# Will this change to a Trainium2 kernel pass its check?

The kernel runs 4 model parts in a row (aimv2, gmlpb, mamba370, rnnt) on the 8 cores of one Trainium2 chip. It is written with Tile and Bass and kept as a source tree under src/, which a build step joins into one file. The check builds it, runs it in the instruction-level simulator with the race detector on, and compares the outputs with a reference. The source before the change passes.

## The change

~~~diff
--- a/src/common/stream.py
+++ b/src/common/stream.py
@@ -1,13 +1,20 @@
-from src.common.arena import RING, SLOT, SLOTS
+from src.common.arena import RING, SLOT
 from src.common.lanes import Lane
 from src.common.section import finished
+PIECE, WINDOW = 256 * 1024, 3
+def pieces(out, src):
+    if len(out.shape) != 3 or out.shape[0] != 128:
+        return [(out, src)]
+    n = out.shape[1]
+    step = max(1, PIECE // (2 * 128 * out.shape[2]))
+    return [(out[:, i:min(i + step, n), :], src[:, i:min(i + step, n), :]) for i in range(0, n, step)]
 class Stream:
     def __init__(self, k, loads, slots):
         self.k, self.loads, self.next = k, loads, 0
-        self.lane = [Lane(k.tc, f"slot{s}") for s in range(SLOTS + 1)]
+        self.lane = [Lane(k.tc, f"load{i}") for i in range(WINDOW)]
         self.slot = {load[0]: s for load, s in zip(loads, slots, strict=True)}
         self.holder, self.freed = {}, set()
-        self.credit, self.arrival = {}, {}
+        self.credit, self.arrival, self.turn = {}, {}, 0
         k.lanes += self.lane
         k.loose |= set(self.lane)
     def restart(self):
@@ -26,19 +33,22 @@
         k = self.k
         while upto not in self.holder.values() or self.holder[self.slot[upto]] != upto:
             name, _, parts = self.loads[self.next]
-            t, lane = self.take(k.nc.sync), self.lane[self.slot[name]]
-            for where, src in parts(k):
-                lane.dma(k.nc.sync.dma_start(out=t[where], in_=src))
-            self.arrival[name] = lane.n
-            finished(k, name, (lane, lane.n))
+            t, at = self.take(k.nc.sync), {}
+            for where, whole in parts(k):
+                for out, src in pieces(t[where], whole):
+                    lane = self.lane[self.turn % WINDOW]
+                    self.turn += 1
+                    lane.hold(k.nc.sync)
+                    at[lane] = lane.dma(k.nc.sync.dma_start(out=out, in_=src))
+            self.arrival[name] = tuple(at.items())
+            finished(k, name, *self.arrival[name])
     def ready(self, engine, *names):
         for name in names:
-            if name in self.arrival:
-                self.lane[self.slot[name]].hold(engine, self.arrival[name])
+            for lane, count in self.arrival.get(name, ()):
+                lane.hold(engine, count)
     def release(self, name, lane, count, last=True, also=()):
         s = self.slot[name]
-        arrived = [(self.lane[s], self.arrival[name])] if name in self.arrival else []
-        finished(self.k, name, *arrived, (lane, count), *also)
+        finished(self.k, name, *self.arrival.get(name, ()), (lane, count), *also)
         if last:
             self.credit[s] = ((lane, count), *also)
             self.freed.add(name)
--- a/src/schedule.py
+++ b/src/schedule.py
@@ -11,14 +11,14 @@
 from src.rnnt.last import last
 from src.rnnt import loads as rnnt_loads
 LOADS = [*gmlpb_loads.POSITION, *aimv2_loads.FIRST, *mamba_loads.W_IN, *aimv2_loads.DOWN[0],
-         *gmlpb_loads.W_IN, gmlpb_loads.W_OUT[0], aimv2_loads.DOWN[1][0], gmlpb_loads.W_OUT[1], aimv2_loads.DOWN[1][1], mamba_loads.W_OUT[2], aimv2_loads.DOWN[1][2],
+         *gmlpb_loads.W_IN, gmlpb_loads.W_OUT[0], aimv2_loads.DOWN[1][0], gmlpb_loads.W_OUT[1], mamba_loads.W_OUT[2], *aimv2_loads.DOWN[1][1:],
          *mamba_loads.W_OUT[:2], *rnnt_loads.GATES[2:], *rnnt_loads.GATES[:2], *rnnt_loads.DENSE]
 SLOT = [*range(14), 1,
         0, 2, 3,
         4, 5, 6,
         7, 0, 2, 14,
-        8, 10, 9,
-        0, 11, 13, 12,
+        8, 10,
+        0, 9, 11, 13, 12,
         2, 7, 1, 14,
         10, 3, 13, 12, 0]
 def run(k):
~~~

## Review

The diff replaces one lane per slot by three rotating lanes and reorders the loads and slots. The first hunk in src/common/stream.py leads to the old file: how do take, restart, ready and release order a load after the readers of its slot?

~~~text
$ cat -n src/common/stream.py | sed -n '1,60p'
1	from src.common.arena import RING, SLOT, SLOTS
2	from src.common.lanes import Lane
3	from src.common.section import finished
4	class Stream:
5	    def __init__(self, k, loads, slots):
6	        self.k, self.loads, self.next = k, loads, 0
7	        self.lane = [Lane(k.tc, f"slot{s}") for s in range(SLOTS + 1)]
8	        self.slot = {load[0]: s for load, s in zip(loads, slots, strict=True)}
9	        self.holder, self.freed = {}, set()
10	        self.credit, self.arrival = {}, {}
11	        k.lanes += self.lane
12	        k.loose |= set(self.lane)
13	    def restart(self):
14	        self.credit, self.arrival = {}, {}
15	    def take(self, engine):
16	        name, shape, _ = self.loads[self.next]
17	        s = self.slot[name]
18	        old = self.holder.get(s)
19	        assert old is None or old in self.freed, f"{name} would overwrite {old}, which is still in use"
20	        for lane, count in self.credit.pop(s, ()):
21	            lane.hold(engine, count)
22	        self.holder[s] = name
23	        self.next += 1
24	        return self.k.place(name, RING + SLOT * s, shape)
25	    def issue(self, upto):
26	        k = self.k
27	        while upto not in self.holder.values() or self.holder[self.slot[upto]] != upto:
28	            name, _, parts = self.loads[self.next]
29	            t, lane = self.take(k.nc.sync), self.lane[self.slot[name]]
30	            for where, src in parts(k):
31	                lane.dma(k.nc.sync.dma_start(out=t[where], in_=src))
32	            self.arrival[name] = lane.n
33	            finished(k, name, (lane, lane.n))
34	    def ready(self, engine, *names):
35	        for name in names:
36	            if name in self.arrival:
37	                self.lane[self.slot[name]].hold(engine, self.arrival[name])
38	    def release(self, name, lane, count, last=True, also=()):
39	        s = self.slot[name]
40	        arrived = [(self.lane[s], self.arrival[name])] if name in self.arrival else []
41	        finished(self.k, name, *arrived, (lane, count), *also)
42	        if last:
43	            self.credit[s] = ((lane, count), *also)
44	            self.freed.add(name)
~~~

The old file answers: take holds on the credit that release stored, then issue sends the pieces on the lane of the slot. The new issue calls Lane.hold with no count and uses the value that Lane.dma returns. The import of Lane leads to src/common/lanes.py: what does hold wait for by default, what does dma return, and who increments?

~~~text
$ cat -n src/common/lanes.py | sed -n '1,60p'
1	class Lane:
2	    def __init__(self, tc, name):
3	        self.sem, self.n, self.seen = tc.alloc_semaphore(name), 0, {}
4	    def restart(self):
5	        self.n, self.seen = 0, {}
6	    def __call__(self, inst, by=1):
7	        inst.then_inc(self.sem, by)
8	        self.n += by
9	        return self.n
10	    def dma(self, inst):
11	        return self(inst, 16)
12	    def hold(self, engine, count=None):
13	        count = self.n if count is None else count
14	        if count > self.seen.get(engine.engine, 0):
15	            engine.wait_ge(self.sem, count)
16	            self.seen[engine.engine] = count
17	class Ring:
18	    def __init__(self, items):
19	        self.items, self.turn = list(items), -1
20	        self.credit = [None] * len(self.items)
21	    def take(self, *engines):
22	        self.turn += 1
23	        credit = self.credit[self.turn % len(self.items)]
24	        for lane, count in credit or ():
25	            for engine in engines:
26	                lane.hold(engine, count)
27	        return self.items[self.turn % len(self.items)]
28	    def give(self, *credit):
29	        self.credit[self.turn % len(self.items)] = credit
30	class Steps:
31	    def __init__(self, k):
32	        self.k, self.at, self.reader = k, {}, {}
33	    def need(self, engine, *names):
34	        for name in names:
35	            lane, count = self.at[name]
36	            lane.hold(engine, count)
37	    def mark(self, name, lane, inst):
38	        self.at[name] = (lane, lane(inst))
39	    def take(self, engine, buffer, reader):
40	        if buffer in self.reader:
41	            self.need(engine, self.reader[buffer])
42	        self.reader[buffer] = reader
~~~

Lane.hold at src/common/lanes.py:12-16 waits for every increment so far when count is absent, so a lane carries one piece in flight; Lane.dma returns the total after its 16. The import of finished at src/common/stream.py:3 leads here: what does finished do with several lane and count pairs, and when does restart run?

~~~text
$ cat -n src/common/section.py | sed -n '1,70p'
1	from contextlib import contextmanager
2	@contextmanager
3	def section(k, name):
4	    for lane in k.lanes:
5	        lane.restart()
6	    k.stream.restart()
7	    k.used, k.early, done = {}, {}, {}
8	    with k.tc.tile_critical(name=name, done=done):
9	        yield
10	        ends = [(lane, lane.n) for lane in k.lanes if lane.n and lane not in k.loose]
11	        for tensor_name, tensor in k.used.items():
12	            for lane, count in k.early.get(tensor_name, ends):
13	                done.setdefault((lane.sem, count), []).append(tensor[:])
14	        for lane in k.lanes:
15	            if lane.n:
16	                done.setdefault((lane.sem, lane.n), [])
17	    k.used = None
18	def finished(k, names, *at):
19	    last = {}
20	    for lane, count in at:
21	        last[lane] = max(count, last.get(lane, 0))
22	    at = tuple(last.items())
23	    for n in [names] if isinstance(names, str) else names:
24	        k.early[n] = at
25	def behind(k):
26	    t = k["scrap"]
27	    k.dve(k.nc.vector.memset(t[0:1, 0:1], 0.0))
28	    k.act(k.nc.scalar.copy(t[32:33, 0:1], k["eps"][32:33, :]))
29	    if k.pool.n:
30	        k.pool.hold(k.nc.gpsimd)
31	        k.pool(k.nc.gpsimd.memset(t[64:65, 0:1], 0.0))
~~~

The second file of the diff, src/schedule.py, reorders LOADS and SLOT: in which order does run call the parts around gmlpb, aimv2 and mamba?

~~~text
$ cat -n src/schedule.py | sed -n '1,80p'
1	from src.aimv2 import loads as aimv2_loads
2	from src.aimv2.attention import attention
3	from src.aimv2.dense import dense
4	from src.common import exchange, outputs
5	from src.gmlpb import loads as gmlpb_loads
6	from src.gmlpb.config import RUN
7	from src.gmlpb.dense_out import dense_out
8	from src.gmlpb.spatial import spatial
9	from src.mamba370 import loads as mamba_loads
10	from src.mamba370.sequence import sequence
11	from src.rnnt.last import last
12	from src.rnnt import loads as rnnt_loads
13	LOADS = [*gmlpb_loads.POSITION, *aimv2_loads.FIRST, *mamba_loads.W_IN, *aimv2_loads.DOWN[0],
14	         *gmlpb_loads.W_IN, gmlpb_loads.W_OUT[0], aimv2_loads.DOWN[1][0], gmlpb_loads.W_OUT[1], aimv2_loads.DOWN[1][1], mamba_loads.W_OUT[2], aimv2_loads.DOWN[1][2],
15	         *mamba_loads.W_OUT[:2], *rnnt_loads.GATES[2:], *rnnt_loads.GATES[:2], *rnnt_loads.DENSE]
16	SLOT = [*range(14), 1,
17	        0, 2, 3,
18	        4, 5, 6,
19	        7, 0, 2, 14,
20	        8, 10, 9,
21	        0, 11, 13, 12,
22	        2, 7, 1, 14,
23	        10, 3, 13, 12, 0]
24	def run(k):
25	    attention(k)
26	    turn = "R e S t -> S e R t"
27	    exchange.send(k, (k["recv1a"][:], k["send1a"][:], turn), (k["recv1b"][:], k["send1b"][:], turn))
28	    dense(k)
29	    exchange.send(k, (k["recv2"][:], k["gvn"][:].rearrange("p (s f) -> p s f", s=8), f"R (t q) S f -> S (R t) q f;t={RUN}"))
30	    spatial(k)
31	    exchange.send(k, *[(k[f"recv3_{q}"][:], k[f"send3_{q}"][:], "R f S t -> S f R t") for q in range(2)])
32	    dense_out(k)
33	    exchange.send(k, (k["recv4"][:], k["send4"][:], "R p q l -> S p R q l"))
34	    arrived = k.nc.gpsimd.tensor_copy(k["ghalf"][0:1, 0:1], k["recv4"][0:1, 0, 0, 0:1])
35	    early = outputs.gather_early(k, arrived)
36	    sequence(k)
37	    exchange.send(k, *[(k[f"recv5_{f}"][:], k[f"send5_{f}"][:], "R p S l -> S p R l") for f in range(2)])
38	    arrived = k.nc.gpsimd.tensor_copy(k["ghalf"][0:1, 1:2], k["recv5_1"][0:1, 0, 0:1])
39	    with k.tc.issue_after(arrived.ins):
40	        exchange.send(k, *[(k[f"recvb_{i}"][:], k[f"sendb_{i}"][:], "R p S q l -> S p R q l") for i in range(2)])
41	    outputs.store_early(k, *early)
42	    last(k)
43	    outputs.late(k, arrived)
~~~

finished at src/common/section.py:18-24 keeps the greatest count per lane, and section at 4-16 restarts lanes and passes the last counts to Tile. Hazards named: A, slot 0 taken sooner than its tenant is released or in a cycle of waits on sync; B, pieces that miss bytes or cut a wrong axis; C, a shared lane met early or read as the old slot lane; D, lanes tied across sections. Where do issue, release, ready, lane and arrival occur over src, for A and C?

~~~text
$ grep -rnE 'stream|\.loose|\.arrival|tile_critical|section\(|SLOTS|\.issue\(' src
src/main.py:5:from src.common.stream import Stream
src/main.py:25:    k.stream = Stream(k, schedule.LOADS, schedule.SLOT)
src/aimv2/down.py:10:        k.stream.ready(nc.tensor, f"down{n}{f // 8}")
src/aimv2/down.py:32:            k.stream.ready(nc.tensor, f"down{n}{f // 8}")
src/aimv2/down.py:41:            k.stream.release(f"down{n}{j}", k.pe, k.pe.n)
src/aimv2/project.py:12:            k.stream.ready(nc.tensor, f"wo{h // 4}")
src/aimv2/project.py:28:                k.stream.release(f"wo{j}", k.pe, c)
src/aimv2/dense.py:15:    with section(k, "aimv2_dense"):
src/aimv2/dense.py:21:            k.stream.release(f"wp{h}", *sums.at[f"WS{4 * h + 3}"])
src/aimv2/dense.py:23:        k.stream.issue("wzv")
src/aimv2/dense.py:30:        k.stream.issue("wpg")
src/aimv2/dense.py:38:        k.stream.take(nc.vector)
src/aimv2/dense.py:42:                k.stream.issue(ISSUE[g])
src/aimv2/dense.py:82:        k.stream.issue("wout1")
src/aimv2/attention.py:47:    with section(k, "aimv2_attention"):
src/aimv2/attention.py:60:        k.stream.issue("wo0")
src/aimv2/attention.py:62:        k.stream.issue("up2")
src/aimv2/attention.py:104:        k.stream.issue("gate3")
src/aimv2/gate_up.py:20:            k.stream.ready(k.nc.tensor, name)
src/aimv2/gate_up.py:28:                k.stream.release(f"{m}{f // 4}", k.pe, k.pe.n)
src/aimv2/gate_up.py:30:                k.stream.release("gu5", k.pe, k.pe.n)
src/common/section.py:3:def section(k, name):
src/common/section.py:6:    k.stream.restart()
src/common/section.py:8:    with k.tc.tile_critical(name=name, done=done):
src/common/section.py:10:        ends = [(lane, lane.n) for lane in k.lanes if lane.n and lane not in k.loose]
src/common/kit.py:25:        self.loose = set(self.io)
src/common/arena.py:10:SLOTS = 14
src/common/arena.py:11:EXTRA = RING + SLOT * SLOTS
src/common/stream.py:1:from src.common.arena import RING, SLOT, SLOTS
src/common/stream.py:7:        self.lane = [Lane(k.tc, f"slot{s}") for s in range(SLOTS + 1)]
src/common/stream.py:10:        self.credit, self.arrival = {}, {}
src/common/stream.py:12:        k.loose |= set(self.lane)
src/common/stream.py:14:        self.credit, self.arrival = {}, {}
src/common/stream.py:32:            self.arrival[name] = lane.n
src/common/stream.py:36:            if name in self.arrival:
src/common/stream.py:37:                self.lane[self.slot[name]].hold(engine, self.arrival[name])
src/common/stream.py:40:        arrived = [(self.lane[s], self.arrival[name])] if name in self.arrival else []
src/common/exchange.py:14:    with k.tc.collective(replica_groups=CORES, shared_outs=[s[0] for s in sets], sems=len(sets), stream="outputs", alternate_barrier_sems=True) as cc:
src/gmlpb/dense_in.py:31:        k.stream.ready(nc.tensor, name)
src/gmlpb/dense_in.py:53:            k.stream.ready(nc.tensor, *[name for name, *_ in pieces])
(68 lines in all)
~~~

The grep shows issue calls at src/aimv2/dense.py:23, 30, 42 and 82, and a take on vector at line 38; it was cut at 40 of 68 lines, so users of the lanes beyond it are open. For hazards A and C: what do ISSUE and the lines around each take show of the released slots and the order on sync?

~~~text
$ cat -n src/aimv2/dense.py | sed -n '1,80p'
1	from src.aimv2 import gate_up
2	from src.aimv2.down import first_out, first_sums
3	from src.aimv2.project import Own
4	from src.common import vectors
5	from src.common.dims import ACT, GELU, LN_EXP, SILU
6	from src.common.lanes import Steps
7	from src.common.section import behind as ending, finished, section
8	from src.gmlpb import dense_in, offset
9	from src.gmlpb.loads import constants
10	from src.mamba370 import weights
11	EARLY = 4
12	ISSUE = {1: "down01", 2: "win1", 4: "win2", 5: "down10"}
13	def dense(k):
14	    nc = k.nc
15	    with section(k, "aimv2_dense"):
16	        own = Own(k)
17	        sums = Steps(k)
18	        for h in (1, 0):
19	            for c in range(4):
20	                offset.row_sum(k, sums, 4 * h + c)
21	            k.stream.release(f"wp{h}", *sums.at[f"WS{4 * h + 3}"])
22	        diagonal = offset.diagonal(k, sums)
23	        k.stream.issue("wzv")
24	        rows = constants(k, k.io[0])
25	        own.last_sums()
26	        own.sums(0)
27	        own.last_root()
28	        c = own.sums(1)
29	        k.pe.hold(nc.sync, c)
30	        k.stream.issue("wpg")
31	        ready = [own.last_turn(k.bank[6])]
32	        own.root()
33	        for lane, c in ready:
34	            lane.hold(nc.tensor, c)
35	        gate_up.ahead(k, 0, (k.bank[0], k.bank[1]))
36	        ready += own.turn((k.bank[7], k.bank[6]))
37	        gate_up.ahead(k, 1, (k.bank[2], k.bank[3]))
38	        k.stream.take(nc.vector)
39	        nc.scalar.preload_act_table_set(SILU)
40	        def behind(g):
41	            if g in ISSUE:
42	                k.stream.issue(ISSUE[g])
43	            if g == 1:
44	                weights.halves(k)
45	            if 2 <= g <= 4:
46	                weights.fold(k, g - 2)
47	        ready = gate_up.gate_up(k, ready, behind)
48	        nc.scalar.preload_act_table_set(LN_EXP)
49	        k.act(nc.scalar.activation(k["hf"][:], k["spread"][:, vectors.A_LOG], ACT.Exp))
50	        k.dve.hold(nc.tensor, ready[-2])
51	        weights.tap_diagonals(k)
52	        pieces = [(k.bank[6], slice(0, 384)), (k.bank[4], slice(384, 512))]
53	        counts = [first_sums(k, 0, bank, cols=cols, late=(gate_up.GROUPS[-1][0], ready[-1])) for bank, cols in pieces]
54	        k.io[0].hold(nc.tensor, rows)
55	        k.io[0].hold(nc.vector, rows)
56	        seconds = [k.bank[b] for b in (5, 7, 0)]
57	        dense_in.open_second(k, seconds)
58	        places = [k.bank[b] for b in (1, 2, 3, 6)]
59	        k.pool.hold(nc.tensor, diagonal)
60	        counts += [offset.product(k, i, places[i]) for i in range(3)]
61	        ready = dense_in.norm_in(k, [(lambda i=i, p=p: first_out(k, 0, *p, counts[i]), p[1]) for i, p in enumerate(pieces)], k.bank[4])
62	        nc.scalar.preload_act_table_set(GELU)
63	        k.dve.hold(nc.tensor, ready - 4)
64	        counts.append(offset.product(k, 3, places[3]))
65	        engines = ((nc.scalar, k.act), (nc.vector, k.dve))
66	        added = [offset.product_out(k, i, places[i], counts[2 + i], *engines[i % 2]) for i in range(4)]
67	        finished(k, "goff", *added[2:])
68	        done = dense_in.second_half(k, ready, seconds)
69	        nc.scalar.preload_act_table_set(LN_EXP)
70	        c = dense_in.norm_second(k, done)
71	        ready = dense_in.rstd_second(k, c)
72	        send = dense_in.scale_second(k, ready)
73	        finished(k, "gvn", (k.dve, send))
74	        nc.scalar.preload_act_table_set(GELU)
75	        banks = [k.bank[b] for b in (3, 1, 2)]
76	        for lane, c in added:
77	            lane.hold(nc.tensor, c)
78	        counts = dense_in.first_half(k, banks)
79	        pairs = (k.bank[6], k.bank[4]), seconds[0:2]
80	        sums = gate_up.later(k, 0, pairs[0])
~~~

Lines 23-42 of src/aimv2/dense.py give issues to wzv, wpg, down01, win1, win2 and down10, with a take on vector at 38; wout1 is sought later, so slot release order is not shown yet. gmlpb_loads stands in the changed LOADS. For hazards A and B: what names, shapes, parts and source views do these loads have?

~~~text
$ cat -n src/gmlpb/loads.py | sed -n '1,60p'
1	from src.common.dims import A, AB, ABC, rows_a
2	from src.gmlpb.config import DIM, HALF, OURS, T
3	ALL = slice(None)
4	def _w_in(j):
5	    return lambda k: [(ALL, k.ins["gmlpb_w_in0"][:, 1024 * j:1024 * j + 1024].rearrange("(k p) n -> p k n", p=128))]
6	def _w_pos(h):
7	    def parts(k):
8	        w = k.ins["gmlpb_w_pos0"]
9	        out = [((slice(0, A), c), rows_a(w, T)[4 * h + c]) for c in range(4)]
10	        for lo, n in ((A, 4), (AB, 32)):
11	            rows = w[480:512, :] if n == 4 else w[512:768, :]
12	            out.append((slice(lo, lo + n), rows.rearrange("(c r) s -> r c s", c=8)[:, 4 * h:4 * h + 4]))
13	        return out
14	    return parts
15	def _w_out(h):
16	    def parts(k):
17	        w = k.ins["gmlpb_w_out0"]
18	        whole, pairs = w.rearrange("(c f) n -> f c n", f=OURS)[0:128], w.rearrange("(j h f) n -> h f j n", h=2, f=OURS)[:, 128:192]
19	        if h == 0:
20	            return [(ALL, whole[:, 0:6])]
21	        return [((ALL, slice(0, 2)), whole[:, 6:8]), *[((slice(64 * i, 64 * i + 64), slice(2, 6)), pairs[i]) for i in range(2)]]
22	    return parts
23	POSITION = [(f"wp{h}", [ABC, 4, T], _w_pos(h)) for h in range(2)]
24	W_IN = [(f"win{j}", [128, 4, 1024], _w_in(j)) for j in (1, 2, 0)]
25	W_OUT = [(f"wout{h}", [128, 6, DIM], _w_out(h)) for h in range(2)]
26	def constants(k, lane):
27	    ins, row, start = k.ins, k["brow"], k.nc.sync.dma_start
28	    lane.dma(start(out=row[32:33, :], in_=ins["gmlpb_b_in0"].unsqueeze(0)[:, HALF:2 * HALF]))
29	    lane.dma(start(out=row[96:97, 0:512], in_=ins["gmlpb_b_out0"].unsqueeze(0)))
30	    return lane.n
~~~

src/gmlpb/loads.py:4-25 gives names and rank 3 source views for the cut axis; the 64-row pairs and the short rows stay whole in pieces, which for win{j} supports closure of B. For hazard A, the lines cut from the grep and the names of the other loads are needed: where do release and issue occur, and what do the other load lists hold?

~~~text
$ grep -rnE 'stream\.(issue|release|take|lane|arrival|slot|turn)|^(FIRST|W_IN|W_OUT|DOWN|GATES|DENSE) =|^    *(\[|\*|\().*\[128|def parts|\(f?"[a-z0-9{}/ *]+", \[128' src
src/aimv2/down.py:41:            k.stream.release(f"down{n}{j}", k.pe, k.pe.n)
src/aimv2/project.py:28:                k.stream.release(f"wo{j}", k.pe, c)
src/aimv2/plan.py:17:    **{f"xn{i}": (W + 36864 + 2048 * i, [128, DIM], BF16) for i in range(XN)},
src/aimv2/plan.py:18:    **{f"xt{i}": (W + 45056 + 2048 * i, [128, DIM], BF16) for i in range(TILES)},
src/aimv2/plan.py:19:    **{f"p{i}": (W + 36864 + 2560 * i, [128, T], BF16) for i in range(NP)},
src/aimv2/plan.py:20:    **{f"pT{i}": (W + 45056 + 2560 * i, [128, TILES, 128], BF16) for i in range(NT)},
src/aimv2/dense.py:21:            k.stream.release(f"wp{h}", *sums.at[f"WS{4 * h + 3}"])
src/aimv2/dense.py:23:        k.stream.issue("wzv")
src/aimv2/dense.py:30:        k.stream.issue("wpg")
src/aimv2/dense.py:38:        k.stream.take(nc.vector)
src/aimv2/dense.py:42:                k.stream.issue(ISSUE[g])
src/aimv2/dense.py:82:        k.stream.issue("wout1")
src/aimv2/attention.py:60:        k.stream.issue("wo0")
src/aimv2/attention.py:62:        k.stream.issue("up2")
src/aimv2/attention.py:104:        k.stream.issue("gate3")
src/aimv2/loads.py:10:FIRST = [(f"wo{j}", [128, 4, 1024], _cols("aimv2_w_o", 0, 1024, 512 * j, 512 * j + 512)) for j in range(2)]
src/aimv2/loads.py:13:FIRST += [("gu5", [128, 2, 8, 256], _two(2560, 256))]
src/aimv2/loads.py:14:DOWN = [[(f"down{n}{j}", [128, 8, 512], _down(n, j, cnt)) for j, cnt in enumerate((8, 8, 6))] for n in range(2)]
src/aimv2/gate_up.py:28:                k.stream.release(f"{m}{f // 4}", k.pe, k.pe.n)
src/aimv2/gate_up.py:30:                k.stream.release("gu5", k.pe, k.pe.n)
src/common/arena.py:15:        self.slab = nc.alloc_sbuf_tensor("arena", [128, TOTAL], mybir.dt.uint8)
src/common/arena.py:17:        self.bank = [nc.alloc_psum_tensor(f"bank{b}", [128, 512], F32) for b in range(8)]
src/common/vectors.py:5:FIRST = {"gmlpb_g_a0": 0, "gmlpb_b_a0": 4, "mamba370_g_a": 8, "mamba370_g_o": 16, "taps": 32, "rnnt_g_m": 48, "rnnt_b_m": 52, "rnnt_b_mup": 56,
src/gmlpb/config.py:7:def parts(q):
src/gmlpb/dense_in.py:61:        k.stream.release(f"win{j}", pe, pe.n)
src/gmlpb/dense_out.py:29:            k.stream.release(f"wout{h}", pe, c)
src/gmlpb/loads.py:7:    def parts(k):
src/gmlpb/loads.py:16:    def parts(k):
src/gmlpb/loads.py:24:W_IN = [(f"win{j}", [128, 4, 1024], _w_in(j)) for j in (1, 2, 0)]
src/gmlpb/loads.py:25:W_OUT = [(f"wout{h}", [128, 6, DIM], _w_out(h)) for h in range(2)]
src/gmlpb/spatial.py:9:FIRST = 6
src/mamba370/sequence.py:22:        k.stream.issue("rin0")
src/mamba370/sequence.py:74:        k.stream.release("wf", k.pe, k.pe.n)
src/mamba370/sequence.py:111:        k.stream.issue("rin1")
src/mamba370/sequence.py:126:        k.stream.release("mwos", *s.at["Y3"])
src/mamba370/plan.py:17:    **{n: (CONST + 2688 + 64 * i, [128, 4, 4], F32) for i, n in enumerate(("xb", "ab", "da", "runp"))},
src/mamba370/steps.py:36:def parts(k, s, bank):
src/mamba370/own.py:48:                        k.stream.release(f"mwo{h}", k.pe, k.pe.n)
src/mamba370/weights.py:19:    k.stream.release(name, dve, dve(last), last=part > 0)
src/mamba370/loads.py:13:W_IN = [("wzv", [128, 2, 8, 256], _zv), ("wpg", [128, 8, 260], _pg), ("wf", [128, 4, 772], None)]
(53 lines in all)
~~~

For A the greps place issues in attention, dense and sequence, but the list was cut and no printed issue names down11, down12 or mwos; rin0, issued at src/mamba370/sequence.py:22, comes after all three in LOADS. src/aimv2/dense.py:82 issues wout1 and the file goes on. For hazard A, with win2 in slot 0 of SLOT: what lies after line 80, and does it issue the loads whose order changed?

~~~text
$ cat -n src/aimv2/dense.py | sed -n '80,140p'
80	        sums = gate_up.later(k, 0, pairs[0])
81	        k.pe.hold(nc.sync, sums[1])
82	        k.stream.issue("wout1")
83	        gelued = list(dense_in.gelu_first(k, counts, banks))
84	        k.act.hold(nc.tensor, done[1])
85	        gate_up.later(k, 1, pairs[1], 0, EARLY)
86	        end = gate_up.later_out(k, 0, pairs[0], sums)
87	        for b, c in zip((0, 3, 1, 2), [done[2], *gelued]):
88	            finished(k, f"bank{b}", (k.act, c))
89	        finished(k, ["bank4", "bank6", "hid"], (k.dve, end))
90	        ending(k)
~~~

src/aimv2/dense.py:80-90 ends with wout1 issued and no issue of down11 or mwos, so who sends them is still open. For hazard A, a narrower search over src asks: which lines issue a load, and which release win or down tiles?

~~~text
$ grep -rnE 'stream\.issue\(|stream\.take\(|stream\.release\(f?"(win|down|w|m)|\("mwo|f"mwo\{|^W_OUT|^FIRST|^    FIRST|for .* in FIRST|\.ready\(.*(mwo|wout|down|win)|down\.|gate_up\.later|^GATES|^DENSE|\("(rin|rg)|with section' src
src/aimv2/down.py:10:        k.stream.ready(nc.tensor, f"down{n}{f // 8}")
src/aimv2/down.py:32:            k.stream.ready(nc.tensor, f"down{n}{f // 8}")
src/aimv2/down.py:41:            k.stream.release(f"down{n}{j}", k.pe, k.pe.n)
src/aimv2/project.py:28:                k.stream.release(f"wo{j}", k.pe, c)
src/aimv2/dense.py:15:    with section(k, "aimv2_dense"):
src/aimv2/dense.py:21:            k.stream.release(f"wp{h}", *sums.at[f"WS{4 * h + 3}"])
src/aimv2/dense.py:23:        k.stream.issue("wzv")
src/aimv2/dense.py:30:        k.stream.issue("wpg")
src/aimv2/dense.py:38:        k.stream.take(nc.vector)
src/aimv2/dense.py:42:                k.stream.issue(ISSUE[g])
src/aimv2/dense.py:80:        sums = gate_up.later(k, 0, pairs[0])
src/aimv2/dense.py:82:        k.stream.issue("wout1")
src/aimv2/dense.py:85:        gate_up.later(k, 1, pairs[1], 0, EARLY)
src/aimv2/dense.py:86:        end = gate_up.later_out(k, 0, pairs[0], sums)
src/aimv2/attention.py:47:    with section(k, "aimv2_attention"):
src/aimv2/attention.py:60:        k.stream.issue("wo0")
src/aimv2/attention.py:62:        k.stream.issue("up2")
src/aimv2/attention.py:104:        k.stream.issue("gate3")
src/aimv2/loads.py:10:FIRST = [(f"wo{j}", [128, 4, 1024], _cols("aimv2_w_o", 0, 1024, 512 * j, 512 * j + 512)) for j in range(2)]
src/aimv2/loads.py:12:    FIRST += [(f"{m}{_j}", [128, 8, 512], _cols(f"aimv2_w_{m}", 512 * _j, 512)) for m in ("gate", "up")]
src/aimv2/loads.py:13:FIRST += [("gu5", [128, 2, 8, 256], _two(2560, 256))]
src/aimv2/gate_up.py:8:FIRST, LAST, ALL = (0, ABC), (ABC, D), (0, OWN)
src/common/vectors.py:5:FIRST = {"gmlpb_g_a0": 0, "gmlpb_b_a0": 4, "mamba370_g_a": 8, "mamba370_g_o": 16, "taps": 32, "rnnt_g_m": 48, "rnnt_b_m": 52, "rnnt_b_mup": 56,
src/common/vectors.py:32:    for name, lo in FIRST.items():
src/gmlpb/dense_in.py:61:        k.stream.release(f"win{j}", pe, pe.n)
src/gmlpb/dense_out.py:11:    with section(k, "gmlpb_out"):
src/gmlpb/dense_out.py:15:        k.stream.ready(nc.tensor, "wout0", "wout1")
src/gmlpb/dense_out.py:29:            k.stream.release(f"wout{h}", pe, c)
src/gmlpb/dense_out.py:39:        multiplied = gate_up.later_mul(k, 1, (k.bank[5], k.bank[7]))
src/gmlpb/loads.py:25:W_OUT = [(f"wout{h}", [128, 6, DIM], _w_out(h)) for h in range(2)]
src/gmlpb/spatial.py:9:FIRST = 6
src/gmlpb/spatial.py:13:    with section(k, "gmlpb_spatial"):
src/gmlpb/spatial.py:30:        sums = gate_up.later(k, 1, pair, EARLY)
src/gmlpb/spatial.py:31:        gate_up.later_tanh(k, 1, pair[0], sums[0])
src/mamba370/partial.py:13:        k.stream.ready(g, "mwos")
src/mamba370/sequence.py:17:    with section(k, "mamba_sequence"):
src/mamba370/sequence.py:22:        k.stream.issue("rin0")
src/mamba370/sequence.py:74:        k.stream.release("wf", k.pe, k.pe.n)
src/mamba370/sequence.py:111:        k.stream.issue("rin1")
src/mamba370/sequence.py:126:        k.stream.release("mwos", *s.at["Y3"])
(54 lines in all)
~~~

The lists, again cut at 40, show issue of rin0 at src/mamba370/sequence.py:22 and rin1 at 111, none in the printed gmlpb lines, and win{j} released at dense_in.py:61. The swap is then likely inside one issue. For A: what precedes line 22, and what else stands on sync there?

~~~text
$ cat -n src/mamba370/sequence.py | sed -n '10,89p'
10	from src.mamba370.project import Project, in_order
11	from src.rnnt import drive, loop
12	from src.rnnt.loads import biases
13	EXP = "exp_and_others"
14	def sequence(k):
15	    nc, bank = k.nc, k.bank
16	    act, dve = (nc.scalar, k.act), (nc.vector, k.dve)
17	    with section(k, "mamba_sequence"):
18	        s = Steps(k)
19	        p, mix, part = Project(k, s), Mix(k, s, bank[5:7]), Partial(k, s)
20	        in_order(k, s)
21	        s.need(nc.sync, "in4")
22	        k.stream.issue("rin0")
23	        rows = biases(k, k.io[0])
24	        p.dense("3", bank[1])
25	        steps.sizes(k, s, bank[7])
26	        part.gain()
27	        p.evac("3", *dve)
28	        p.dense("2", bank[2])
29	        steps.logs(k, s, bank[7])
30	        nc.scalar.preload_act_table_set(EXP)
31	        p.dense("0", bank[0])
32	        p.evac("2", *dve)
33	        steps.softplus(k, s)
34	        steps.run(k, s, bank[7])
35	        p.dense("1", bank[1], "E3")
36	        p.evac("0", *act)
37	        steps.parts(k, s, bank[7])
38	        steps.rows(k, s, bank[7])
39	        p.evac("1", *act)
40	        p.conv("2", bank[3])
41	        steps.rows_out(k, s, bank[7])
42	        p.conv("3", bank[4])
43	        p.tanh("2")
44	        mix.spread(0)
45	        p.silu("2")
46	        mix.spread(1)
47	        p.tanh("3")
48	        mix.cut(0)
49	        p.conv("1", bank[3], "U2")
50	        p.silu("3")
51	        mix.near(0)
52	        mix.cut(1)
53	        p.conv("0", bank[4], "U3")
54	        p.tanh("1")
55	        mix.near(1)
56	        link.links(k, s, [bank[2], bank[0], bank[7]])
57	        p.silu("1")
58	        p.tanh("0")
59	        p.dense("z1", bank[1], "E1")
60	        link.diagonal(k, s)
61	        mix.far(0)
62	        p.silu("0")
63	        link.behind(k, s)
64	        mix.acc = bank[3:5]
65	        mix.spread(2)
66	        mix.skip(0, "U1")
67	        link.turn_values(k, s, bank[7], "behind")
68	        mix.far(1)
69	        mix.cut(2)
70	        mix.join(0)
71	        mix.spread(3)
72	        mix.skip(1, "U0")
73	        p.dense("z0", bank[2], "behind")
74	        k.stream.release("wf", k.pe, k.pe.n)
75	        p.tanh("z1")
76	        link.values(k, s, bank[7])
77	        mix.near(2)
78	        mix.product(0)
79	        mix.cut(3)
80	        mix.join(1)
81	        mix.far(2)
82	        mix.product(1)
83	        p.silu("z1")
84	        p.tanh("z0")
85	        mix.near(3)
86	        mix.join(2)
87	        mix.far(3)
88	        mix.product(2)
89	        p.silu("z0")
~~~

Line 22 issues up to rin0 before win2's slot gains any credit in that section, and line 21 makes sync need in4; mwos and the down loads then likely go in that one issue. Hazard B remains for aimv2, mamba370 and rnnt: do their source views match the rank 3 targets that pieces cuts on axis 1?

~~~text
$ grep -rnE 'return lambda k: \[|return \[\(|ins\["(aimv2|mamba370|rnnt)_w|ins\[(name|w)|^ +\(?\[?\(f?"(m|r|d|h|w)[a-z0-9{}]*", \[|^(W_OUT|GATES|DENSE)|out\.append|RANGE|for _j in|w\.rearrange|w\[.*rearrange' src
src/aimv2/project.py:67:            out.append((lane, lane(last)))
src/aimv2/attention.py:37:            out.append(f"C{f - 2}_1")
src/aimv2/attention.py:42:            out.append(f"P{f - 3}")
src/aimv2/loads.py:5:    return lambda k: [(ALL, k.ins[name][k0:k1, lo:lo + n].rearrange("(k p) n -> p k n", p=128))]
src/aimv2/loads.py:7:    return lambda k: [((ALL, i), k.ins[f"aimv2_w_{m}"][:, lo:lo + n].rearrange("(k p) n -> p k n", p=128)) for i, m in enumerate(("gate", "up"))]
src/aimv2/loads.py:9:    return lambda k: [((ALL, slice(0, cnt)), k.ins["aimv2_w_down"][1024 * j:1024 * j + 128 * cnt, 512 * n:512 * n + 512].rearrange("(k p) n -> p k n", p=128))]
src/aimv2/loads.py:11:for _j in range(5):
src/common/outputs.py:7:    return [(a, t[0:A, :]), (b, t[A:AB, :])] + ([(c, t[AB:ABC, :])] if n == ABC else [])
src/common/outputs.py:10:    return [(part(n), t[D * n:D * n + D, :]) for n in range(2)]
src/common/outputs.py:13:    return [(part(j), t[64 * j:64 * j + A]) for j in range(2)]
src/common/vectors.py:36:            src = ins[name].rearrange("(k p) -> k p", p=128)
src/gmlpb/config.py:6:    return [(OURS * t, 128)] if t < 8 else [(2 * OURS * (t - 8) + 128 + OURS * i, 64) for i in range(2)]
src/gmlpb/config.py:8:    return [(slice(64 * i, 64 * i + 64), slice(128, 192)) for i in range(2)] if q else [(slice(0, 128), slice(0, 128))]
src/gmlpb/dense_in.py:10:        out.append((f"win{f // 1024}", f % 1024, step))
src/gmlpb/dense_in.py:59:        out.append(pe(last))
src/gmlpb/loads.py:5:    return lambda k: [(ALL, k.ins["gmlpb_w_in0"][:, 1024 * j:1024 * j + 1024].rearrange("(k p) n -> p k n", p=128))]
src/gmlpb/loads.py:12:            out.append((slice(lo, lo + n), rows.rearrange("(c r) s -> r c s", c=8)[:, 4 * h:4 * h + 4]))
src/gmlpb/loads.py:18:        whole, pairs = w.rearrange("(c f) n -> f c n", f=OURS)[0:128], w.rearrange("(j h f) n -> h f j n", h=2, f=OURS)[:, 128:192]
src/gmlpb/loads.py:20:            return [(ALL, whole[:, 0:6])]
src/gmlpb/loads.py:21:        return [((ALL, slice(0, 2)), whole[:, 6:8]), *[((slice(64 * i, 64 * i + 64), slice(2, 6)), pairs[i]) for i in range(2)]]
src/gmlpb/loads.py:25:W_OUT = [(f"wout{h}", [128, 6, DIM], _w_out(h)) for h in range(2)]
src/mamba370/own.py:26:        out.append((c, k.act(nc.scalar.activation(k["sq"][:, f], m[:], ACT.Square))))
src/mamba370/loads.py:4:    wu = k.ins["mamba370_w_u"][:, bass.ds(k.core * 256, 256)]
src/mamba370/loads.py:5:    return [((ALL, 0), k.ins["mamba370_w_z"].rearrange("(k p) n -> p k n", p=128)), ((ALL, 1), wu.rearrange("(k p) n -> p k n", p=128))]
src/mamba370/loads.py:7:    return [((ALL, ALL, slice(0, 256)), k.ins["mamba370_w_u"][:, 2048:2304].rearrange("(k p) n -> p k n", p=128)),
src/mamba370/loads.py:8:            ((ALL, ALL, slice(256, 260)), k.ins["mamba370_w_dt"].rearrange("(k p) n -> p k n", p=128))]
src/mamba370/loads.py:10:    return lambda k: [(ALL, k.ins["mamba370_w_o"][1024 * h:1024 * h + 1024, 0:512].rearrange("(k p) n -> p k n", p=128))]
src/mamba370/loads.py:12:    return [(ALL, k.ins["mamba370_w_o"][bass.ds(k.core * 256, 256), 512:1024].rearrange("(f p) n -> p f n", p=128))]
src/mamba370/loads.py:14:W_OUT = [*[(f"mwo{h}", [128, 8, 512], _out(h)) for h in range(2)], ("mwos", [128, 2, 512], _own)]
src/rnnt/drive.py:4:GATES = (("r", 0, 3), ("n", 2, 4), ("z", 1, 6))
src/rnnt/loads.py:3:    return lambda k: [((ALL, ALL, g), k.ins[name][256 * h:256 * h + 256, 512 * g:512 * g + 512].rearrange("(k p) n -> p k n", p=128)) for g in range(3)]
src/rnnt/loads.py:5:    return lambda k: [((ALL, ALL, slice(c, c + 256)), k.ins[name][k0:k1, lo + c:lo + c + 256].rearrange("(k p) n -> p k n", p=128)) for c in range(0, n, 256)]
src/rnnt/loads.py:6:GATES = [(f"rin{h}", [128, 2, 3, 512], _gates("rnnt_w_in", h)) for h in range(2)]
src/rnnt/loads.py:7:GATES += [(f"rback{h}", [128, 2, 3, 512], _gates("rnnt_w_back", h)) for h in range(2)]
src/rnnt/loads.py:8:DENSE = [("rwo", [128, 4, 512], _plain("rnnt_w_o", 0, 512, 0, 512))]
src/rnnt/loads.py:9:DENSE += [(f"rup{h}", [128, 4, 1024], _plain("rnnt_w_mup", 1024 * h, 1024, 0, 512)) for h in range(2)]
src/rnnt/loads.py:10:DENSE += [(f"rdn{h}", [128, 8, 512], _plain("rnnt_w_mdown", 0, 512, 1024 * h, 1024 * h + 1024)) for h in range(2)]
src/build.py:194:        out.append(f"# ---- {name}")
~~~

The last grep answers B: the printed views of aimv2, gmlpb, mamba370 and rnnt loads that have 128 rows put the rows first and the axis to be cut second, as their targets do, so the cut on axis 1 fits. Open: who first holds rin0's slots at line 22, and Tile's handling of the counts. Does the changed kernel pass the check?

## Verdict

1. The change sends loads in pieces over three rotating lanes and puts mwos ahead of down11; the slots move with the names, so mwos keeps 0 and down11 keeps 9.
2. Counts: before, each slot had a lane. Now sync waits for a lane's whole total before the next piece (lanes.py:12-16), so the count kept per lane in arrival is met by that piece and its predecessors alone. A tensor's greatest count per lane covers its pieces there; ready holds each such lane.
3. Reuse: take (stream.py:18-21) still asserts the release and holds on the credit. dense.py:82 stops at wout1, before both swapped loads; the next issue printed is rin0 at sequence.py:22, which takes both. restart has cleared credits there, so the swap adds no wait on sync at that point.
4. Blocking: the new waits on sync are met by DMAs already sent by sync, so they add delay and no cycle. sequence.py:23 sends the biases later.
5. Views: the loads files show rank 3 sources cut like their targets; rows below 128 and rank 2 parts stay whole.
6. Sections: finished keeps each lane's greatest count, and section.py:11-16 passes several pairs per tensor, as ends already can. Tile's own treatment of them was not read and weighs as open, as do grep lists cut at 40 lines. The greatest risk, shared lanes, comes out ordered; a pass is likely.

Forecast: passes.

## The check

~~~text
tile_stack_aimv2_gmlpb_mamba370_rnnt.py: 51 modules, 2279 lines
Relative error of output 0 in the simulator: 3.613e-03
Relative error of output 1 in the simulator: 5.555e-03
Relative error of output 2 in the simulator: 7.398e-03
Relative error of output 3 in the simulator: 8.639e-03
1 passed
~~~

## What the pass rests on

The check passed with relative errors up to 8.639e-03. The choice on which safety rests most is likely the hold before each piece in src/common/stream.py, since later pieces share a lane with earlier ones. Before taking it away: how do the libraries declare SemaphoreRace beside RaceCondition?

~~~text
$ grep -rnE 'SemaphoreRace|semaphore race|RaceCondition' lib/concourse
(library or docs, not printed)
~~~

SemaphoreRace is a subclass of RaceCondition, declared at lib/concourse/race_detector.pyi:42. The grep leads to that file: does a wait below the total of unordered DMA increments raise, and as which kind?

~~~text
$ cat -n lib/concourse/race_detector.pyi | sed -n '100,175p'
(library or docs, not printed)
~~~

Those stub lines did not show whether a wait below the total raises, or which kind; they speak of ring order and of an increment spread over descriptors. The choice rests on src/common/stream.py, whose pieces share three lanes. Without the hold before each piece, does the race detector still accept the intermediate counts that ready waits for?

The hold on sync before each piece lets a lane carry one DMA in flight, so a count stored in arrival can be reached by that piece and its predecessors alone. Without it, two or more DMAs on one lane are in flight together, and each adds 16 in several parts. Parts from a later tensor's piece can then lift the semaphore to the count of an earlier tensor while bytes of the earlier one are missing. A wait of ready on such a count can be met by different increments, which should be reported as a semaphore race.

~~~diff
--- a/src/common/stream.py
+++ b/src/common/stream.py
@@ -38,7 +38,6 @@
                 for out, src in pieces(t[where], whole):
                     lane = self.lane[self.turn % WINDOW]
                     self.turn += 1
-                    lane.hold(k.nc.sync)
                     at[lane] = lane.dma(k.nc.sync.dma_start(out=out, in_=src))
             self.arrival[name] = tuple(at.items())
             finished(k, name, *self.arrival[name])
~~~

The build likely succeeds and the run stops with SemaphoreRace on a load lane, at a wait for a count that increments of later pieces on that lane could also meet.

~~~text
tile_stack_aimv2_gmlpb_mamba370_rnnt.py: 51 modules, 2278 lines
E   concourse.bass_interp.WorkerRaceCondition: Worker process crashed during simulation: 1 (exit code 1), 2 (exit code 1), 3 (exit code 1), 4 (exit code 1), 5 (exit code 1), 6 (exit code 1), 7 (exit code 1), 8 (exit code 1)
E   Worker 1 raised bass_rust.SemaphoreRace: SP (I-142) increments semaphore 121:load0 from 32 to 48 and is not ordered after Pool (I-547)'s wait for it >= 32, which can be met by SP (I-135) (incremented it to 16), SP (I-138) (incremented it to 32) and also by SP (I-138) (incremented it to 32) and this update: on hardware the wait may pass after either.
E   (The other workers' errors are in this exception's `raised`, and on stderr.)
1 failed
~~~

## Why

The pass rests on `lane.hold(k.nc.sync)` in `src/common/stream.py`: before each piece, sync waits until the chosen lane has reached its total, so a count kept in `arrival` is met before the next piece on that lane is sent. With that line removed, the run stopped with SemaphoreRace on `load0`: Pool's wait for 32 could be met by I-135 and I-138, and also by I-138 and I-142, which takes the count to 48. That isolates the hold; the swap of `mwos` and `down11` and the cut in `pieces` passed with it, but no run tested either alone. The pattern of these runs, on the load lanes: waits for a kept count held where that count had been reached before the lane's next load was sent, and one failed where a later piece was sent without that order.

Read before the verdict: src/common/stream.py:1-60, src/common/lanes.py:1-60, src/common/section.py:1-70, src/schedule.py:1-80, src/aimv2/dense.py:1-80, src/gmlpb/loads.py:1-60, src/aimv2/dense.py:80-140, src/mamba370/sequence.py:10-89.
